# Will this change to a Trainium2 kernel pass its check?

The kernel runs 3 model parts in a row (internlm, longf, tinymoe) on the 8 cores of one Trainium2 chip. It is written with Tile and Bass and kept as a source tree under src/, which a build step joins into one file. The check builds it, runs it in the instruction-level simulator with the race detector on, and compares the outputs with a reference. The source before the change passes.

## The change

~~~diff
--- a/src/internlm/gather.py
+++ b/src/internlm/gather.py
@@ -17,14 +17,21 @@
     g, s = k.nc.gpsimd, k.s
     for arm in g.switch_core_id(n=IDS):
         signal(g, arm, 0, getattr(s, f"{name}{rank(arm)}"), s.sts)
-def hear_sp(k, names):
-    sp, s = k.nc.sync, k.s
-    for arm in sp.switch_core_id(n=IDS):
+def spin(k):
+    g = k.nc.gpsimd
+    for _ in range(20):
+        for arm in g.switch_core_id(n=IDS):
+            for _ in range(8):
+                g.nop()
+def hear_pool(k, names):
+    g, s = k.nc.gpsimd, k.s
+    for arm in g.switch_core_id(n=IDS):
         if rank(arm) == 0:
             for name in names:
                 for r in range(8):
-                    sp.wait_ge(getattr(s, f"{name}{r}"), 1)
-                    sp.nop()
+                    g.wait_ge(getattr(s, f"{name}{r}"), 1)
+                    g.memset(k.t.tb, 0.0).then_inc(s.mk, 1)
+                    g.wait_ge(s.mk, 8 * names.index(name) + r + 1)
 def sent_pool(k):
     k.nc.gpsimd.wait_ge(k.s.x1s, 8 * GROUP * (8 + 2 * 4))
 
--- a/src/internlm/plan.py
+++ b/src/internlm/plan.py
@@ -14,7 +14,7 @@
     "x": (A, (128, 5, 2048), BF), "wq": (A + 20480, (128, 16, 256), BF), "wk": (A + 28672, (128, 16, 128), BF), "wv": (A + 32768, (128, 16, 128), BF),
     "wo": (B, (128, 16, 1024), BF), "mixT": (B + 32768, (128, 8, 2, 160), BF),
 }
-LOCAL = "con sq tx xe acc rp ra ve kt ke sc mx ex rc nm pt te pv me oo ys nt nv zy".split()
+LOCAL = "mk con sq tx xe acc rp ra ve kt ke sc mx ex rc nm pt te pv me oo ys nt nv zy".split()
 REMOTE = ["x1r0", "x1r1", "y0c", "y0r"] + [f"{n}{r}" for n in ("pa", "pb", "pc") for r in range(8)]
 SENT = ["x1s", "y0cs", "y0s", "sts"]
 def load(k):
--- a/src/schedule.py
+++ b/src/schedule.py
@@ -14,7 +14,6 @@
     lplan.load_big(k)
     lplan.load_small(k)
     mplan.load_small(k)
-    gather.hear_sp(k, ("pa", "pb", "pc"))
 def attention_pe(k):
     turn.pe(k, 0)
     turn.pe(k, 1)
@@ -126,6 +125,11 @@
     for n in range(3):
         output.dve(k, n)
 def attention_pool(k):
+    gather.tell(k, "pa")
+    gather.spin(k)
+    gather.tell(k, "pb")
+    k.nc.gpsimd.wait_ge(k.s.sts, 2)
+    gather.hear_pool(k, ("pa", "pb"))
     consts.pool(k)
     project.sums(k, 0, k.nc.gpsimd)
     project.sums(k, 1, k.nc.gpsimd)
@@ -136,7 +140,6 @@
     gather.pool(k, 2)
     gather.pool(k, 3)
     gather.pool(k, 4)
-    gather.tell(k, "pa")
     deliver.credit_pool(k)
     handover.pool(k)
     gather.sent_pool(k)
@@ -179,11 +182,7 @@
 def longf_pool(k):
     handover.sent_pool(k)
     deliver.pool(k)
-    k.nc.gpsimd.wait_ge(k.s.lk, 1)
-    gather.tell(k, "pb")
     scatter.pool(k)
-    gather.tell(k, "pc")
-    k.nc.gpsimd.wait_ge(k.s.sts, 3)
 def mlp_sp(k):
     mplan.load_pieces(k, 0, 6)
 def mlp_pe(k):
~~~

## Review

The diff moves the signals pa and pb in src/schedule.py, drops pc, and removes hear_sp from src/internlm/gather.py, which waited on all three from the sync engine. The first question is what the functions of src/internlm/gather.py do, and which engine the remote increments use.

~~~text
$ cat -n src/internlm/gather.py | sed -n '1,60p'
1	from src.common.exchange import send, signal
2	from src.common.routes import IDS, order, rank, to_any
3	from src.internlm.config import FIRST, GROUP, OWN, tile_of
4	def pool(k, i):
5	    g, t, s = k.nc.gpsimd, k.t, k.s
6	    g.wait_ge(s.me, GROUP * (i + 1))
7	    for arm in g.switch_core_id(n=IDS):
8	        for peer in order(rank(arm)):
9	            for h in range(GROUP):
10	                to = t.mixT[:, rank(arm), h]
11	                if i == 0:
12	                    lo = 128 * h + FIRST * (tile_of(peer) - 1)
13	                    send(g, to_any(arm, peer), to[:, 0:FIRST], t.mine[:, 0, lo : lo + FIRST], s.x1r0, s.x1s)
14	                elif i == tile_of(peer):
15	                    send(g, to_any(arm, peer), to[:, FIRST:OWN], t.mine[:, i, 128 * h : 128 * h + 128], s.x1r1, s.x1s)
16	def tell(k, name):
17	    g, s = k.nc.gpsimd, k.s
18	    for arm in g.switch_core_id(n=IDS):
19	        signal(g, arm, 0, getattr(s, f"{name}{rank(arm)}"), s.sts)
20	def hear_sp(k, names):
21	    sp, s = k.nc.sync, k.s
22	    for arm in sp.switch_core_id(n=IDS):
23	        if rank(arm) == 0:
24	            for name in names:
25	                for r in range(8):
26	                    sp.wait_ge(getattr(s, f"{name}{r}"), 1)
27	                    sp.nop()
28	def sent_pool(k):
29	    k.nc.gpsimd.wait_ge(k.s.x1s, 8 * GROUP * (8 + 2 * 4))
~~~

The lines show that tell sends one signal to core 0 on the semaphore named by the sender's rank, counted in sts, and that hear_sp waits on each semaphore on sync. The new hear_pool writes k.t.tb and increments s.mk. The question is where tb, mk, pa, pb, pc, sts, REMOTE, SENT and LOCAL are set and used over the whole of src/.

~~~text
$ grep -rnE '\btb\b|\bmk\b|\bsts\b|"p[abc]"|\bp[abc][0-7]?\b|REMOTE|SENT|LOCAL|def signal|hear_sp|\btell\(' src
src/tinymoe/reduce.py:17:    k.nc.scalar.copy(k.t.part[:, 512 * b : 512 * b + 512], k.bank[b][0:TOKENS]).then_inc(k.s.pa, 1)
src/tinymoe/reduce.py:20:    for sem, value, peers in ((s.pd, 1, range(0, 2)), (s.pa, 1, range(2, 5)), (s.pd, 2, range(5, 8))):
src/tinymoe/reduce.py:32:    dve.tensor_tensor(t.tb, t.s1[:, 0], t.s1[:, 1], ALU.add).then_inc(su, 1)
src/tinymoe/reduce.py:38:        send(g, to_any(arm, 0), t.y2[:, SLICE * me : SLICE * me + SLICE], t.tb, s.x7r, s.x7s)
src/tinymoe/layer.py:73:    tb = pools.keep.tile([T, 192], BF, name="mtb")
src/tinymoe/layer.py:74:    nc.vector.tensor_copy(tb[:], tot[:])
src/tinymoe/layer.py:77:        send_all(nc, "y2", lambda me: [(0, k.y2[:, 192 * me : 192 * me + 192], tb[:])], recv, sent, lambda me: 0 if me else CORES)
src/tinymoe/plan.py:12:    "tb": (R4 + 9952, (96, 192), BF), "diag": (R2 + 3712, (96, 5, 96), BF),
src/tinymoe/plan.py:15:LOCAL = "gp gq rq xs hp hw mg mu sl sb hd dw yy pd pa su zy2".split()
src/tinymoe/plan.py:16:REMOTE = ["x5r", "x6r", "x7r"]
src/tinymoe/plan.py:17:SENT = ["x5s", "x6s", "x7s"]
src/main.py:33:    sems = {n: tc.alloc_semaphore(n, fresh=True) for n in internlm.REMOTE + longf.REMOTE + tinymoe.REMOTE}
src/main.py:34:    sems |= {n: tc.alloc_semaphore(n) for n in internlm.LOCAL + longf.LOCAL + tinymoe.LOCAL + internlm.SENT + longf.SENT + tinymoe.SENT}
src/schedule.py:17:    gather.hear_sp(k, ("pa", "pb", "pc"))
src/schedule.py:139:    gather.tell(k, "pa")
src/schedule.py:183:    gather.tell(k, "pb")
src/schedule.py:185:    gather.tell(k, "pc")
src/schedule.py:186:    k.nc.gpsimd.wait_ge(k.s.sts, 3)
src/internlm/plan.py:17:LOCAL = "con sq tx xe acc rp ra ve kt ke sc mx ex rc nm pt te pv me oo ys nt nv zy".split()
src/internlm/plan.py:18:REMOTE = ["x1r0", "x1r1", "y0c", "y0r"] + [f"{n}{r}" for n in ("pa", "pb", "pc") for r in range(8)]
src/internlm/plan.py:19:SENT = ["x1s", "y0cs", "y0s", "sts"]
src/internlm/gather.py:16:def tell(k, name):
src/internlm/gather.py:19:        signal(g, arm, 0, getattr(s, f"{name}{rank(arm)}"), s.sts)
src/internlm/gather.py:20:def hear_sp(k, names):
src/common/routes.py:10:    there = PhysicalAddress.from_phys(int(arm) - arm.pa.phys + logical_to_physical_core_id(arm.logical - rank(arm) + peer))
src/common/routes.py:11:    return there.pnc, there.rid, get_fabric().get_dma_mask(arm.pa.rid, int(arm.pa.se_id), there.rid, int(there.se_id))
src/common/exchange.py:5:def signal(g, arm, peer, recv, sent):
src/longf/handover.py:4:from src.longf.config import LOCAL_TILE
src/longf/handover.py:11:            to, here = to_any(arm, peer), LOCAL_TILE[peer // 4]
src/longf/handover.py:21:        halves = sum(tile_of(rank(arm)) in here for here in LOCAL_TILE)
src/longf/config.py:11:LOCAL_TILE = ({1: 0, 2: 1, 3: 2}, {4: 0, 3: 1, 2: 2})
src/longf/config.py:12:LOCAL_TOKEN = (0, 64, 128, 192, 128, 192, 0, 64)
src/longf/layer.py:61:            for j, mk in masks:
src/longf/layer.py:62:                nc.tensor.matmul(s[:, 128 * j : 128 * j + 128], k.ident[:], mk[:], start=False, stop=mk is masks[-1][1])
src/longf/plan.py:18:LOCAL = "bb lk lq ld la lo st pr rs ct xb xf xt xv up ge dn dc dd zz yb zy1".split()
src/longf/plan.py:19:REMOTE = ["x2r0", "x2r1", "x2r2", "x2o", "x3r", "x4r", "x4b", "y1c", "y1r"]
src/longf/plan.py:20:SENT = ["x2s", "x3s", "x4s", "y1cs", "y1s"]
src/longf/scatter.py:3:from src.longf.config import FIRST_UNIT, HEADS, LOCAL_TOKEN, UNITS
src/longf/scatter.py:10:            lo = LOCAL_TOKEN[peer]
~~~

The grep showed the placed tile tb in src/tinymoe/plan.py:12 at R4 + 9952 and in src/tinymoe/reduce.py:32 and 38, a local name tb for another tile in src/tinymoe/layer.py:73-77, and the semaphores allocated in src/main.py:33-34, REMOTE ones with fresh=True. Hazards named: the memset of tb landing on another live tile in R4; the two signals and the sts wait; the unused pc semaphores; the queue order on gpsimd. The question is how src/main.py places tiles and semaphores.

~~~text
$ cat -n src/main.py | sed -n '1,60p'
1	from types import SimpleNamespace
2	from src import schedule
3	from src.common import arena, consts, stream
4	from src.internlm import plan as internlm
5	from src.longf import plan as longf
6	from src.tinymoe import plan as tinymoe
7	EIGHT = ("core_a", "core_b", "hbm")
8	FOUR = ("core_b", "hbm")
9	def input_shard_spec():
10	    return {
11	        **{f"internlm_{n}": (None, EIGHT) for n in ("w_q", "w_k", "w_v")},
12	        **{f"longf_{n}": (None, FOUR) for n in ("w_q", "w_k", "w_v", "w_up")}, "longf_w_down": (FOUR, None),
13	        **{f"longf_{n}": (FOUR,) for n in ("b_q", "b_k", "b_v", "b_up")},
14	        **{f"tinymoe_{n}": (EIGHT, None, None) for n in ("w_gate", "w_up", "w_down")}, "tinymoe_gates": (None, EIGHT),
15	    }
16	def section(k, name, begun, outputs, programs):
17	    k.t.used.clear()
18	    done = {}
19	    with k.tc.tile_critical(name=name, done=done):
20	        if begun:
21	            k.nc.sync.nop().then_inc(begun, 1)
22	        for program in programs:
23	            program(k)
24	        if begun:
25	            done[begun, 1] = [k.every, *(k.t.tensors[n] for n in sorted(k.t.used - set(outputs)))]
26	        done.update({(sem, 1): [k.t.tensors[n]] for n, sem in outputs.items()})
27	def tile_stack_internlm_longf_tinymoe_kernel(tc, ins, outs):
28	    nc = tc.nc
29	    k = SimpleNamespace(nc=nc, tc=tc, ins=ins, outs=outs)
30	    k.ring, k.big = stream.semaphores(tc)
31	    k.t = arena.place(nc, {**consts.PLACES, **internlm.PLACES, **longf.PLACES, **tinymoe.PLACES})
32	    k.bank, k.bank16, k.every = arena.banks(nc)
33	    sems = {n: tc.alloc_semaphore(n, fresh=True) for n in internlm.REMOTE + longf.REMOTE + tinymoe.REMOTE}
34	    sems |= {n: tc.alloc_semaphore(n) for n in internlm.LOCAL + longf.LOCAL + tinymoe.LOCAL + internlm.SENT + longf.SENT + tinymoe.SENT}
35	    sems |= {n: tc.alloc_semaphore(n) for n in ("go1", "go2", "go3", "go4", "y0d", "y1d", "y2d")}
36	    k.s = SimpleNamespace(**sems)
37	    section(k, "attention", k.s.go1, {}, schedule.ATTENTION)
38	    section(k, "longf", k.s.go2, {}, schedule.LONGF)
39	    section(k, "arrival", None, {"y0": k.s.y0d}, schedule.ARRIVAL)
40	    nc.sync.dma_start(outs[0].rearrange("(i p) n -> p i n", p=128), k.t.y0)
41	    section(k, "mlp", k.s.go3, {}, schedule.MLP)
42	    section(k, "experts", k.s.go4, {"y1": k.s.y1d, "y2": k.s.y2d}, schedule.EXPERTS)
43	    for h in range(2):
44	        nc.scalar.dma_start(outs[1].rearrange("(r t) (h n) -> h t r n", t=64, h=2)[h], k.t.y1[64 * h : 64 * h + 64])
45	    nc.sync.dma_start(outs[2][:], k.t.y2)
~~~

The grep pointed to src/tinymoe/plan.py:12 for the tile tb and src/tinymoe/plan.py:15 for the local semaphores of tinymoe, its own pa among them. Hazard: the new memset of tb at the start of attention_pool may share bytes with a tile of another layer. The question is which tiles of this file lie at R4, and how tinymoe tiles are sized.

~~~text
$ cat -n src/tinymoe/plan.py | sed -n '1,50p'
1	from src.common import stream
2	from src.common.arena import R1, R2, R4, SLOTS
3	from src.common.routes import EIGHT
4	from src.common.types import BF, F32
5	from src.longf.config import BIGS
6	from src.tinymoe.config import CHUNKS, LOAD_GATES, PIECES, SOURCES, WIDTH
7	PLACES = {
8	    "h": (R1 + 41600, (128, 3, 12, 32), BF), "y2": (R1 + 7808, (96, 1536), BF), "part": (R2 + 3712, (96, 1536), F32),
9	    "sg": (R2 + 19072, (128, 2, 4, 96), F32), "hid3": (R2 + 12928, (128, 2, 4, 96), BF), "s1": (R2 + 35200, (96, 4, 192), F32),
10	    "got": (R4, (96, 8, 192), F32), "gm": (R4 + 6400, (128, 12), BF), "gt": (R4 + 6432, (96, 5), BF),
11	    "gtf": (R4 + 6464, (96, 5), F32), "gb": (R4 + 6496, (128, 5, 96), F32), "xn": (R4 + 8416, (128, 384), BF), "hown": (R4 + 9184, (128, 12, 32), BF),
12	    "tb": (R4 + 9952, (96, 192), BF), "diag": (R2 + 3712, (96, 5, 96), BF),
13	    **{f"piece{j}": (SLOTS[j % len(SLOTS)], (128, 4, 1536) if kind == "down" else (128, 12, 512), BF) for j, (kind, _) in enumerate(PIECES)},
14	}
15	LOCAL = "gp gq rq xs hp hw mg mu sl sb hd dw yy pd pa su zy2".split()
16	REMOTE = ["x5r", "x6r", "x7r"]
17	SENT = ["x5s", "x6s", "x7s"]
18	def room(k, j):
19	    s = k.s
20	    if j == 0:
21	        return [(s.lk, 3), (s.lq, 3)]
22	    if j < 3:
23	        return [(s.lo, 1)]
24	    if j < 5:
25	        return [(s.oo, 3), (s.up, 1)]
26	    if j < 6:
27	        return [(s.zz, 1)]
28	    entered = [(s.x5r, EIGHT * SOURCES)]
29	    if j < 9:
30	        return [(s.lo, 1), (s.up, 3), (s.dn, 2), *entered]
31	    return [(s.mg, 1), (s.mu, 1), (s.mg, 2), (s.mu, 2), (s.dw, 1), (s.mg, 3)][j - 9 : j - 8]
32	def load_small(k):
33	    stream.small(k.nc, k.ring, LOAD_GATES, [(k.t.gt, k.ins["tinymoe_gates"][:]), (k.t.gm, k.ins["tinymoe_g_m"].rearrange("(p c) -> p c", c=CHUNKS))])
34	def load_pieces(k, lo, hi):
35	    loads = []
36	    for j in range(lo, hi):
37	        kind, e = PIECES[j]
38	        dst, src = getattr(k.t, f"piece{j}"), k.ins["tinymoe_w_" + kind][e]
39	        if kind == "down":
40	            src = src.rearrange("(f p) n -> p f n", p=128)
41	            parts = [(dst[:, :, lo : lo + 512], src[:, :, lo : lo + 512]) for lo in range(0, WIDTH, 512)]
42	        else:
43	            src = src.rearrange("(p c) n -> p c n", c=CHUNKS)
44	            parts = [(dst[:, c : c + 4], src[:, c : c + 4]) for c in range(0, CHUNKS, 4)]
45	        loads.append((parts, room(k, j)))
46	    stream.large(k.nc, k.big, BIGS + lo, loads)
~~~

The lines of both files show tb as (96, 192) BF at R4 + 9952, so 384 bytes in each partition, and sections whose used tiles are kept in k.t.used. Hazard: another tile over R4 + 9952 to R4 + 10336. From R4 in src/tinymoe/plan.py:2 and 12, the question is which tiles lie at or near R4, and how R4 and the other bases are defined.

~~~text
$ grep -rnE '\b(R4|R3|R2|R1|SLOTS|A|B)\b.*(=|\+)|\(R4' src
src/tinymoe/plan.py:8:    "h": (R1 + 41600, (128, 3, 12, 32), BF), "y2": (R1 + 7808, (96, 1536), BF), "part": (R2 + 3712, (96, 1536), F32),
src/tinymoe/plan.py:9:    "sg": (R2 + 19072, (128, 2, 4, 96), F32), "hid3": (R2 + 12928, (128, 2, 4, 96), BF), "s1": (R2 + 35200, (96, 4, 192), F32),
src/tinymoe/plan.py:10:    "got": (R4, (96, 8, 192), F32), "gm": (R4 + 6400, (128, 12), BF), "gt": (R4 + 6432, (96, 5), BF),
src/tinymoe/plan.py:11:    "gtf": (R4 + 6464, (96, 5), F32), "gb": (R4 + 6496, (128, 5, 96), F32), "xn": (R4 + 8416, (128, 384), BF), "hown": (R4 + 9184, (128, 12, 32), BF),
src/tinymoe/plan.py:12:    "tb": (R4 + 9952, (96, 192), BF), "diag": (R2 + 3712, (96, 5, 96), BF),
src/tinymoe/plan.py:13:    **{f"piece{j}": (SLOTS[j % len(SLOTS)], (128, 4, 1536) if kind == "down" else (128, 12, 512), BF) for j, (kind, _) in enumerate(PIECES)},
src/internlm/plan.py:7:    "gain": (R1, (128, 16), BF), "cs": (R1 + 32, (128, 2, 5, 64), BF), "ssq": (R1 + 1312, (128, 8), F32), "rms": (R1 + 1344, (128, 8), F32),
src/internlm/plan.py:8:    "lnv": (R1 + 1376, (128, 8), F32), "stat": (R1 + 1408, (128, 16, 4), F32), "rot": (R1 + 1664, (128, 2, 4, 3, 64), F32),
src/internlm/plan.py:9:    "qk": (R1 + 7808, (128, 2, 3, 128), BF), "qkT": (R1 + 9344, (128, 3, 640), BF), "v": (R1 + 13184, (128, 5, 128), BF), "hT": (R1 + 14464, (128, 2, 16, 128), BF),
src/internlm/plan.py:10:    "p": (R1 + 22656, (128, 2, 640), BF), "pn": (R1 + 25216, (128, 2, 640), BF), "pT": (R1 + 27776, (128, 2, 640), BF),
src/internlm/plan.py:11:    "mine": (R1 + 30336, (128, 5, 256), BF), "xo": (R1 + 32896, (128, 1024), BF), "xo0": (R1 + 34944, (32, 1024), BF),
src/internlm/plan.py:12:    "yT": (R1 + 36992, (128, 8, 128), BF), "yT0": (R1 + 39040, (128, 8, 32), BF), "yn": (R1 + 39552, (128, 1024), BF), "yn0": (R1 + 30336, (32, 1024), BF),
src/internlm/plan.py:13:    "junk": (R4, (128, 2048), BF), "y0": (R1 + 1664, (128, 5, 2048), BF),
src/internlm/plan.py:14:    "x": (A, (128, 5, 2048), BF), "wq": (A + 20480, (128, 16, 256), BF), "wk": (A + 28672, (128, 16, 128), BF), "wv": (A + 32768, (128, 16, 128), BF),
src/internlm/plan.py:15:    "wo": (B, (128, 16, 1024), BF), "mixT": (B + 32768, (128, 8, 2, 160), BF),
src/common/arena.py:3:R1 = CONST + 2880
src/common/arena.py:4:R2 = R1 + 43904
src/common/arena.py:5:R4 = R2 + 41504
src/common/arena.py:6:A = R4 + 10336
src/common/arena.py:8:B = A + 3 * PIECE
src/common/arena.py:9:C = B + 37888
src/common/arena.py:11:SLOTS = [zone + n * PIECE for zone in (A, B, C) for n in range(3)]
src/longf/plan.py:7:    "q": (R2, (128, 2, 256), BF), "kk": (R2 + 1024, (128, 2, 384), BF), "vv": (R2 + 2560, (128, 3, 192), BF),
src/longf/plan.py:8:    "lx": (R2 + 3712, (128, 3, 2, 3, 128), BF), "lown": (R2 + 8320, (128, 2, 3, 64), BF), "lmix": (R2 + 9088, (64, 3, 256), BF),
src/longf/plan.py:9:    "mixo": (R2 + 10624, (128, 6, 64), BF), "tmp": (R2 + 11392, (128, 384), F32), "x1": (R2 + 12928, (128, 384), F32),
src/longf/plan.py:10:    "x1b": (R2 + 14464, (128, 384), BF), "x1T": (R2 + 15232, (128, 3, 2, 64), BF), "xg": (R2 + 16000, (128, 4, 3, 2, 64), BF), "hid": (R2 + 19072, (128, 6, 256), BF),
src/longf/plan.py:11:    "part2": (R2 + 22144, (128, 2, 768), F32), "got2": (R2 + 28288, (128, 4, 384), F32),
src/longf/plan.py:12:    "y1b": (R2 + 34432, (128, 384), BF), "rows": (R2 + 35200, (128, 1536), BF), "vec": (R2 + 38272, (128, 4, 384), BF),
src/longf/plan.py:13:    "bqk": (R2 + 41344, (128, 4), BF), "bqf": (R2 + 41376, (128, 4), F32), "bn": (R2 + 41408, (128, 6), F32), "mv": (R2 + 41440, (128, 2), F32),
src/longf/plan.py:14:    "ln": (R2 + 41472, (128, 8), F32),
src/longf/plan.py:16:    "wu": (C + 16128, (128, 6, 768), BF), "wd": (C + 25344, (128, 6, 768), BF), "y1": (R1 + 1664, (128, 8, 384), BF),
~~~

The file src/tinymoe/plan.py takes R4 from src/common/arena.py, and src/main.py:31-32 places tiles and banks with the same module. The question is what address each base has, how far each region goes, and whether place refuses overlaps or tracks a tile that is touched.

~~~text
$ cat -n src/common/arena.py | sed -n '1,60p'
1	from src.common.types import BF, F32
2	CONST = 16512
3	R1 = CONST + 2880
4	R2 = R1 + 43904
5	R4 = R2 + 41504
6	A = R4 + 10336
7	PIECE = 12288
8	B = A + 3 * PIECE
9	C = B + 37888
10	assert C + 3 * PIECE <= 229344
11	SLOTS = [zone + n * PIECE for zone in (A, B, C) for n in range(3)]
12	BANKS = {
13	    0: "x transposed (chunks 0..7); internlm output, blocks 0..2 and 6, 7; y0 of tile 0 turned back; longf output and down; expert sum",
14	    1: "x transposed (chunks 8..15); q/k transposed of tiles 3, 4; weights of unit 9; internlm output, blocks 3..5; y0 turned back; longf down; expert sum",
15	    2: "q/k/v, even tiles; scores of unit 9; longf k of tiles 2, 0; weights of odd longf units; longf up; expert sum",
16	    3: "q/k/v, odd tiles; scores of unit 9; longf q/v of tiles 2, 0; mix of odd longf units; longf up; gate, even",
17	    4: "q/k transposed of tiles 0..2, weights of a unit transposed; x1 transposed; up, even",
18	    5: "scores, even units (unit 8 takes 5 and 6); longf k of tile 1; longf up; gate, odd",
19	    6: "scores, odd units; longf q/v of tile 1; norms; longf down; up, odd",
20	    7: "mix of a unit; gates of the expert layer; longf down; selected rows",
21	}
22	class Places:
23	    def __init__(self, tensors):
24	        self.tensors, self.used = tensors, set()
25	    def __getattr__(self, name):
26	        self.used.add(name)
27	        return self.tensors[name]
28	def place(nc, places):
29	    return Places({n: nc.alloc_sbuf_tensor_at(n, list(shape), dtype, offset=at)[:] for n, (at, shape, dtype) in places.items()})
30	def banks(nc):
31	    every = nc.alloc_psum_tensor("banks", [128, 8, 512], F32)
32	    return [every[:, b] for b in range(8)], [every[:, b].bitcast(BF) for b in range(8)], every[:]
~~~

The lines close one hazard: tb ends at R4 + 9952 + 384 = R4 + 10336 = A, hown ends at R4 + 9184 + 768 = R4 + 9952, and junk ends at R4 + 4096, so these do not overlap it; src/longf/plan.py:15 was not shown. From signal in src/internlm/gather.py:1, the question is how many times it raises sts and what it transfers.

~~~text
$ cat -n src/common/exchange.py | sed -n '1,60p'
1	from src.common.routes import for_signal
2	def send(g, to, out, in_, recv, sent):
3	    pid, rid, mask = to
4	    g.remote_dma(out, in_, recv, sent, pid, rid, mask)
5	def signal(g, arm, peer, recv, sent):
6	    pid, rid, mask = for_signal(arm, peer)
7	    g.remote_sem_update(recv, sent, pid, rid, mask)
~~~

The allocation in src/main.py:33 gives fresh=True to the semaphores in REMOTE, pa and pb among them, and the change moves those signals to the start of the kernel. The question is what fresh means in lib/concourse.

~~~text
$ grep -rnE '\bfresh\b|fresh_sem|def alloc_semaphore|def switch_core_id' lib/concourse
(library or docs, not printed)
~~~

The diff hunks at lines 14, 126 and 136 to 186 of src/schedule.py change the order on sync and gpsimd. The question is what stands before and after hear_sp on sync.

~~~text
$ cat -n src/schedule.py | sed -n '1,80p'
1	from src.common import consts, warm
2	from src.internlm import attend, deliver, gather, heads, norm, output, plan, project, turn
3	from src.longf import attend as lattend
4	from src.longf import finish, handover, mlp, parts, scatter
5	from src.longf import output as loutput
6	from src.longf import plan as lplan
7	from src.longf import project as lproject
8	from src.tinymoe import down, enter, experts, gates, reduce
9	from src.tinymoe import plan as mplan
10	def attention_sp(k):
11	    plan.load(k)
12	    lplan.load_heads(k)
13	    plan.load_output(k)
14	    lplan.load_big(k)
15	    lplan.load_small(k)
16	    mplan.load_small(k)
17	    gather.hear_sp(k, ("pa", "pb", "pc"))
18	def attention_pe(k):
19	    turn.pe(k, 0)
20	    turn.pe(k, 1)
21	    project.pe(k, 0, 0, 16)
22	    project.pe(k, 1, 0, 8)
23	    turn.pe(k, 2)
24	    project.pe(k, 1, 8, 16)
25	    for i in range(2, 5):
26	        u = 2 * (i - 2)
27	        project.pe(k, i, 0, 3)
28	        if u:
29	            attend.mix_pe(k, u - 1)
30	        heads.pe(k, i - 2)
31	        project.pe(k, i, 3, 8)
32	        attend.scores_pe(k, u)
33	        attend.scores_pe(k, u + 1)
34	        if i < 4:
35	            turn.pe(k, i + 1)
36	        project.pe(k, i, 8, 12)
37	        if i == 4:
38	            heads.pe(k, 3)
39	        attend.turn_pe(k, u)
40	        project.pe(k, i, 12, 16)
41	        attend.mix_pe(k, u)
42	        attend.turn_pe(k, u + 1)
43	    attend.scores_pe(k, 6)
44	    attend.scores_pe(k, 7)
45	    attend.mix_pe(k, 5)
46	    heads.pe(k, 4)
47	    attend.turn_pe(k, 6)
48	    attend.scores_pe(k, 8)
49	    attend.scores_pe(k, 9)
50	    attend.mix_pe(k, 6)
51	    attend.turn_pe(k, 7)
52	    attend.mix_pe(k, 7)
53	    attend.turn_pe(k, 8)
54	    attend.turn_pe(k, 9)
55	    attend.mix_pe(k, 8)
56	    attend.mix_pe(k, 9)
57	    for n in range(3):
58	        output.pe(k, n)
59	    deliver.pe(k)
60	def attention_act(k):
61	    k.nc.scalar.preload_act_table_set("natural_log_exp_and_others")
62	    norm.act(k, 0)
63	    norm.act(k, 1)
64	    norm.act(k, 2)
65	    project.value_act(k, 0)
66	    for i in range(2, 5):
67	        u = 2 * (i - 2)
68	        heads.act(k, i - 2)
69	        project.value_act(k, i - 1)
70	        if i < 4:
71	            norm.act(k, i + 1)
72	        attend.exp_act(k, u)
73	        attend.exp_act(k, u + 1)
74	        if i == 4:
75	            heads.act(k, 3)
76	        attend.turned_act(k, u)
77	        attend.turned_act(k, u + 1)
78	    attend.exp_act(k, 6)
79	    attend.exp_act(k, 7)
80	    project.value_act(k, 4)
~~~

The lines of src/common/exchange.py:5-7 show one remote_sem_update for each tell, with recv and sts; lib/concourse/tile_rust.pyi:734-748 says that fresh takes an id outside a poison set. Lines 10-17 show hear_sp last among the sync loads. The open hazard is two signals in flight: which rules for remote_sem_update do the docs print?

~~~text
$ grep -rnE 'remote_sem_update|[Ff]resh(=True| id| sem)|(before|until) (a |the |every |its )?(peer|core|receiver)[^.]*(start|began|begun|reset|clear)|start skew|barrier' docs
(library or docs, not printed)
~~~

The docs line that names remote_sem_update, docs/trainium-docs/programming-models/02-tile.md:87, concerns listing a tile in the signal that lets other cores write to it. From the diff, gpsimd also loses wait_ge(s.lk, 1) ahead of scatter.pool. The question is which waits src/longf/scatter.py places itself before it reads its source or sends.

~~~text
$ cat -n src/longf/scatter.py | sed -n '1,50p'
1	from src.common.exchange import send
2	from src.common.routes import IDS, order, rank, to_near
3	from src.longf.config import FIRST_UNIT, HEADS, LOCAL_TOKEN, UNITS
4	def pool(k):
5	    g, t, s = k.nc.gpsimd, k.t, k.s
6	    g.wait_ge(s.me, FIRST_UNIT + UNITS)
7	    for arm in g.switch_core_id(n=IDS):
8	        me = rank(arm)
9	        for peer in order(me)[::2]:
10	            lo = LOCAL_TOKEN[peer]
11	            for h in range(HEADS):
12	                head = HEADS * (me % 4) + h
13	                send(g, to_near(arm, peer), t.mixo[64 * (head % 2) : 64 * (head % 2) + 64, head // 2], t.lmix[:, h, lo : lo + 64], s.x3r, s.x3s)
~~~

The lines show scatter.pool waiting on s.me at FIRST_UNIT + UNITS before its sends of lmix; the producer behind that count was not read, so the lost lk wait remains partly open. The grep showed src/tinymoe/reduce.py:32 and 38 as writer and reader of tb. The question is which waits and sends order them after the start of gpsimd's stream, and what admits the y2 send to core 0.

~~~text
$ cat -n src/tinymoe/reduce.py | sed -n '1,60p'
1	from src.common.exchange import send
2	from src.common.routes import CORES, EIGHT, IDS, SIXTEEN, order, rank, to_any
3	from src.common.types import ALU
4	from src.longf.config import HEADS
5	from src.tinymoe.config import SLICE, TOKENS
6	def clear_pool(k):
7	    k.nc.gpsimd.memset(k.t.y2, 0.0).then_inc(k.s.zy2, 1)
8	    k.nc.gpsimd.wait_ge(k.s.zy2, 1)
9	def copy_dve(k, b):
10	    if b == 0:
11	        k.nc.vector.wait_ge(k.s.x3s, SIXTEEN * 4 * HEADS)
12	    k.nc.vector.wait_ge(k.s.yy, b + 1)
13	    k.nc.vector.tensor_copy(k.t.part[:, 512 * b : 512 * b + 512], k.bank[b][0:TOKENS]).then_inc(k.s.pd, 1)
14	def copy_act(k, b):
15	    k.nc.scalar.wait_ge(k.s.x3s, SIXTEEN * 4 * HEADS)
16	    k.nc.scalar.wait_ge(k.s.yy, b + 1)
17	    k.nc.scalar.copy(k.t.part[:, 512 * b : 512 * b + 512], k.bank[b][0:TOKENS]).then_inc(k.s.pa, 1)
18	def scatter_pool(k):
19	    g, t, s = k.nc.gpsimd, k.t, k.s
20	    for sem, value, peers in ((s.pd, 1, range(0, 2)), (s.pa, 1, range(2, 5)), (s.pd, 2, range(5, 8))):
21	        g.wait_ge(sem, value)
22	        for arm in g.switch_core_id(n=IDS):
23	            for peer in (p for p in order(rank(arm)) if p in peers):
24	                send(g, to_any(arm, peer), t.got[:, rank(arm)], t.part[:, SLICE * peer : SLICE * peer + SLICE], s.x6r, s.x6s)
25	def add_dve(k):
26	    dve, t, su = k.nc.vector, k.t, k.s.su
27	    dve.wait_ge(k.s.x6r, EIGHT * CORES)
28	    dve.tensor_tensor(t.s1, t.got[:, 0:4], t.got[:, 4:8], ALU.add).then_inc(su, 1)
29	    dve.wait_ge(su, 1)
30	    dve.tensor_tensor(t.s1[:, 0:2], t.s1[:, 0:2], t.s1[:, 2:4], ALU.add).then_inc(su, 1)
31	    dve.wait_ge(su, 2)
32	    dve.tensor_tensor(t.tb, t.s1[:, 0], t.s1[:, 1], ALU.add).then_inc(su, 1)
33	def finish_pool(k):
34	    g, t, s = k.nc.gpsimd, k.t, k.s
35	    g.wait_ge(s.su, 3)
36	    for arm in g.switch_core_id(n=IDS):
37	        me = rank(arm)
38	        send(g, to_any(arm, 0), t.y2[:, SLICE * me : SLICE * me + SLICE], t.tb, s.x7r, s.x7s)
39	    for arm in g.switch_core_id(n=IDS):
40	        if rank(arm) < 3:
41	            g.wait_ge(s.x5s, EIGHT * CORES)
42	        if rank(arm) == 0:
43	            g.wait_ge(s.x7r, EIGHT * CORES)
44	    g.clobber_nop([g.lower_ap(t.y2)])
45	    g.nop().then_inc(s.y2d, 1)
46	    g.wait_ge(s.x6s, EIGHT * CORES)
47	    g.wait_ge(s.x7s, EIGHT)
~~~

The lines of src/tinymoe/reduce.py show tb written only behind x6r and su waits, and the x7 send behind su at 3. No hazard read so far fires. Left open, as likely harmless: src/longf/plan.py:15, the producer of lk and me, the semaphore total with mk added, and how remote_sem_update behaves at kernel start. The question is whether the changed kernel passes the check.

## Verdict

1. The change sends pa and pb at the head of gpsimd's stream, drops pc and hear_sp, and lets core 0 hear both on gpsimd, with a memset of tb after each wait.
2. Memory: tb covers R4 + 9952 to R4 + 9952 + 384 = R4 + 10336, which is A (src/common/arena.py:6). hown ends at R4 + 9184 + 768 = R4 + 9952 and junk at R4 + 4096. src/longf/plan.py:15 was not read; an overlap there is unlikely.
3. Order on tb: each memset raises mk and gpsimd waits for it, up to 16. The later writer (src/tinymoe/reduce.py:27-32) waits for x6r, which counts sends that gpsimd issues later (lines 18-24), core 0's own likely among them.
4. Counts: pa0 to pb7 are separate semaphores, one per sender and signal. Each tell passes sts once, so 2 is likely the total. The tinymoe semaphore pa has another name.
5. Blocking: core 0 waits for peers whose gpsimd has the nops and the first signal ahead of those signals, so no cycle appears.
6. Lost waits: scatter.pool still waits for me (src/longf/scatter.py:6). hear_sp waited only on core 0, so sync elsewhere already ran without it.
7. The risk that weighs most is the signal at kernel start, before any other exchange. It stays open: the semaphores are fresh and distinct, so it likely comes out harmless.

Forecast: passes.

## The check

~~~text
tile_stack_internlm_longf_tinymoe.py: 38 modules, 1466 lines
Relative error of output 0 in the simulator: 3.439e-03
Relative error of output 1 in the simulator: 5.620e-03
Relative error of output 2 in the simulator: 6.655e-03
1 passed
~~~

## What the pass rests on

The result shows that the kernel passes, with errors of 3.439e-03, 5.620e-03 and 6.655e-03, but not why. Candidates for the resting place are the bytes of tb, apart from junk at R4, and the wait on mk. The question, from src/internlm/plan.py:13, is which instructions write junk or load x.

~~~text
$ grep -rnE '\bjunk\b|t\.x\b|\.every\b|def (load|act)\(|"y0"' src/internlm
src/internlm/turn.py:10:    chunks = t.x[:, i].rearrange("t (p c) -> t c p", c=CHUNKS)
src/internlm/norm.py:5:def act(k, i):
src/internlm/norm.py:10:    a.activation(t.junk, t.x[:, i], ACT.Square, accum_out=t.ssq[:, i : i + 1]).then_inc(sq, 1)
src/internlm/layer.py:21:        junk = pools.work.tile([128, D], BF, name="junk")
src/internlm/layer.py:23:        nc.scalar.activation(junk[:], xt[:], ACT.Square, accum_out=rms[:])
src/internlm/layer.py:85:    k.y0 = pools.keep.tile([128, NT, D], BF, name="y0", tag="y")
src/internlm/layer.py:109:    with tc.tile_critical(name="y0"):
src/internlm/layer.py:110:        send_all(nc, "y0", lambda me: [(0, k.y0[:, i, 256 * me : 256 * me + 256], k.yn[:, i]) for i in range(NT)], recv, sent, lambda me: 0 if me else NT * CORES)
src/internlm/plan.py:13:    "junk": (R4, (128, 2048), BF), "y0": (R1 + 1664, (128, 5, 2048), BF),
src/internlm/plan.py:20:def load(k):
src/internlm/plan.py:22:    x = [(t.x[:, i], ins["internlm_x"][128 * i : 128 * i + 128, :]) for i in range(TILES)]
src/internlm/attend.py:7:    two = k.every[:, 5:7] if g == 0 else k.every[:, 2:4]
src/internlm/deliver.py:21:def act(k):
src/internlm/heads.py:17:def act(k, i):
~~~

The lines show src/internlm/norm.py:10 writing all of junk on the engine a, from x, and raising sq. That writer starts early, at tile 0. Whether a memset by gpsimd over the same bytes is reported depends on the detector. The question is where lib/concourse judges races.

~~~text
$ grep -rnE 'RaceCondition|[Hh]appens.before|vector.?clock|write.after.write|same.engine.*race|race.*same.engine' lib/concourse
(library or docs, not printed)
~~~

The grep before showed the write of junk at src/internlm/norm.py:10 on an engine named a. The question is which engine a is, which waits stand before that activation, and whether it waits for anything that gpsimd raises after hear_pool in attention_pool, such as the constants semaphore con.

~~~text
$ cat -n src/internlm/norm.py | sed -n '1,40p'
1	from src.common.consts import EPS
2	from src.common.stream import RING
3	from src.common.types import ACT
4	from src.internlm.config import LOAD_X, WIDTH
5	def act(k, i):
6	    a, t, sq, j = k.nc.scalar, k.t, k.s.sq, LOAD_X[i]
7	    if i == 0:
8	        a.wait_ge(k.s.con, EPS)
9	    a.wait_ge(k.ring[j % RING], 16 * (j // RING + 1))
10	    a.activation(t.junk, t.x[:, i], ACT.Square, accum_out=t.ssq[:, i : i + 1]).then_inc(sq, 1)
11	    a.wait_ge(sq, 3 * i + 1)
12	    a.activation(t.lnv[:, i : i + 1], t.ssq[:, i : i + 1], ACT.Ln, scale=1.0 / WIDTH, bias=t.eps6).then_inc(sq, 1)
13	    a.wait_ge(sq, 3 * i + 2)
14	    a.activation(t.rms[:, i : i + 1], t.lnv[:, i : i + 1], ACT.Exp, scale=-0.5).then_inc(sq, 1)
~~~

The grep pointed to lib/concourse/race_detector.pyi:41-54 and 141 for the races. src/internlm/norm.py:6 shows the engine is scalar, and lines 7-8 that tile 0 waits for con at EPS, likely raised by consts.pool behind hear_pool, so junk would be ordered after the memsets. A sync load of x carries no such wait so far. How does the detector judge unordered DMA writes?

~~~text
$ cat -n lib/concourse/race_detector.pyi | sed -n '36,115p'
(library or docs, not printed)
~~~

In src/internlm/plan.py:20-22, load moves internlm_x into x tile by tile. The question is which engine queues those loads, in what order, and whether anything that gpsimd raises stands ahead of them.

~~~text
$ cat -n src/internlm/plan.py | sed -n '1,45p'
1	from src.common import stream
2	from src.common.arena import A, B, R1, R4
3	from src.common.routes import IDS, rank
4	from src.common.types import BF, F32
5	from src.internlm.config import BIG_O, CHUNKS, FIRST, LOAD_XO, TILES, columns_of, tile_of
6	PLACES = {
7	    "gain": (R1, (128, 16), BF), "cs": (R1 + 32, (128, 2, 5, 64), BF), "ssq": (R1 + 1312, (128, 8), F32), "rms": (R1 + 1344, (128, 8), F32),
8	    "lnv": (R1 + 1376, (128, 8), F32), "stat": (R1 + 1408, (128, 16, 4), F32), "rot": (R1 + 1664, (128, 2, 4, 3, 64), F32),
9	    "qk": (R1 + 7808, (128, 2, 3, 128), BF), "qkT": (R1 + 9344, (128, 3, 640), BF), "v": (R1 + 13184, (128, 5, 128), BF), "hT": (R1 + 14464, (128, 2, 16, 128), BF),
10	    "p": (R1 + 22656, (128, 2, 640), BF), "pn": (R1 + 25216, (128, 2, 640), BF), "pT": (R1 + 27776, (128, 2, 640), BF),
11	    "mine": (R1 + 30336, (128, 5, 256), BF), "xo": (R1 + 32896, (128, 1024), BF), "xo0": (R1 + 34944, (32, 1024), BF),
12	    "yT": (R1 + 36992, (128, 8, 128), BF), "yT0": (R1 + 39040, (128, 8, 32), BF), "yn": (R1 + 39552, (128, 1024), BF), "yn0": (R1 + 30336, (32, 1024), BF),
13	    "junk": (R4, (128, 2048), BF), "y0": (R1 + 1664, (128, 5, 2048), BF),
14	    "x": (A, (128, 5, 2048), BF), "wq": (A + 20480, (128, 16, 256), BF), "wk": (A + 28672, (128, 16, 128), BF), "wv": (A + 32768, (128, 16, 128), BF),
15	    "wo": (B, (128, 16, 1024), BF), "mixT": (B + 32768, (128, 8, 2, 160), BF),
16	}
17	LOCAL = "mk con sq tx xe acc rp ra ve kt ke sc mx ex rc nm pt te pv me oo ys nt nv zy".split()
18	REMOTE = ["x1r0", "x1r1", "y0c", "y0r"] + [f"{n}{r}" for n in ("pa", "pb", "pc") for r in range(8)]
19	SENT = ["x1s", "y0cs", "y0s", "sts"]
20	def load(k):
21	    nc, t, ins = k.nc, k.t, k.ins
22	    x = [(t.x[:, i], ins["internlm_x"][128 * i : 128 * i + 128, :]) for i in range(TILES)]
23	    by_chunk = lambda n: ins["internlm_" + n].rearrange("(p c) n -> p c n", c=CHUNKS)
24	    w = [(dst[:, 8 * h : 8 * h + 8], by_chunk(n)[:, 8 * h : 8 * h + 8]) for h in range(2) for dst, n in ((t.wq, "w_q"), (t.wk, "w_k"), (t.wv, "w_v"))]
25	    by_tile = lambda n: ins["internlm_" + n].rearrange("(i p) e -> p i e", p=128)
26	    gain = (t.gain, ins["internlm_g_a"].rearrange("(p c) -> p c", c=CHUNKS))
27	    turn = [(t.cs[:, 0], by_tile("cos")), (t.cs[:, 1], by_tile("sin"))]
28	    stream.small(nc, k.ring, 0, [*x[0:2], gain, *w, x[2], *turn, *x[3:5]])
29	    for j in range(LOAD_XO - 3, LOAD_XO + 1):
30	        nc.sync.wait_ge(k.ring[j % stream.RING], 16 * (j // stream.RING))
31	    for arm in nc.sync.switch_core_id(n=IDS):
32	        me = rank(arm)
33	        rows = [(t.xo, 128 * tile_of(me), 128), (t.xo0, FIRST * (tile_of(me) - 1), FIRST)]
34	        own = [(dst[:, to : to + n], ins["internlm_x"][r : r + m, lo : lo + n]) for dst, r, m in rows for lo, to, n in columns_of(me)]
35	        for j, (dst, src) in enumerate(own, LOAD_XO - 3):
36	            nc.sync.dma_start(dst, src).then_inc(k.ring[j % stream.RING], 16)
37	def load_output(k):
38	    nc, src = k.nc, k.ins["internlm_w_o"].rearrange("(c p) n -> p c n", p=128)
39	    for arm in nc.sync.switch_core_id(n=IDS):
40	        for j in BIG_O:
41	            (lo, to, n), (lo2, to2, n2) = columns_of(rank(arm))
42	            for a, b, m in ((lo, to, n), (lo2, to2, n2 // 2), (lo2 + n2 // 2, to2 + n2 // 2, n2 // 2)):
43	                nc.sync.dma_start(k.t.wo[:, 4 * j : 4 * j + 4, b : b + m], src[:, 4 * j : 4 * j + 4, a : a + m]).then_inc(k.big[j % stream.BIG], 16)
~~~

The detector lines name an engine's clock that a remote DMA takes along to the cores where it lands, but do not print how unordered DMA writes are judged. src/internlm/plan.py:22 and 28 show that x[:, 0] is the first load of the small stream, on sync by the call order in src/schedule.py:10-11, and no wait on a gpsimd semaphore appears in load itself. The question is whether the memset passes when it targets x instead of tb.

The safety rests on the choice of tb as the scratch of hear_pool and on the wait on mk after each memset: its 384 bytes at R4 + 9952 end at A, the write at src/tinymoe/reduce.py:32 stands behind the wait on x6r, which counts sends that gpsimd issues after the memsets, and the send at line 38 stands behind su. With x[:, 0] as the target, gpsimd zeroes bytes that the first load writes. The waits on pa, pb and mk order nothing against that load. The memset and the DMA write should then be an unordered pair on core 0, worker 1.

~~~diff
--- a/src/internlm/gather.py
+++ b/src/internlm/gather.py
@@ -30,7 +30,7 @@
             for name in names:
                 for r in range(8):
                     g.wait_ge(getattr(s, f"{name}{r}"), 1)
-                    g.memset(k.t.tb, 0.0).then_inc(s.mk, 1)
+                    g.memset(k.t.x[:, 0, 0:192], 0.0).then_inc(s.mk, 1)
                     g.wait_ge(s.mk, 8 * names.index(name) + r + 1)
 def sent_pool(k):
     k.nc.gpsimd.wait_ge(k.s.x1s, 8 * GROUP * (8 + 2 * 4))
~~~

The run should fail with a data race, a RaceCondition on worker 1, between the gpsimd memset on x and the DMA that loads tile 0 of x; wrong values in output 0 are the less likely result.

~~~text
tile_stack_internlm_longf_tinymoe.py: 38 modules, 1466 lines
E   concourse.bass_interp.WorkerRaceCondition: Worker process crashed during simulation: 1 (exit code 1)
E   Worker 1 raised bass_rust.RaceCondition: Single-core race (core 0)
E   WRITE(timed_kernel/x_129) without proper synchronization with prior op WRITE(timed_kernel/x_129) which is Pool instruction #5, but this WRITE is only synchronized with Pool instructions through #4. The current op is SDMA packets on HWDGE queue of SP (qSPDynamicHW) engines 0,1,2,3,4,5,6,7,8,9,10,11,12,13,14,15 (#0 on engine 0).
E   Prior Instruction I-26182 :  PL Memset wait:S[pa0]>=1 out=[dt.bfloat16@timed_kernel/x_129_set:[[10240, 128], [1, 192]]] mode=Const constant=0  update:S[mk]++1 layer=timed_kernel
E   Current Instruction I-198 :  SP DMACopy out=[dt.bfloat16@timed_kernel/x_129_set:[[10240, 128], [1, 2048]]] in=[dt.bfloat16@internlm_x_set:[[2048, 128], [1, 2048]]] queue=qSPDynamicHW mode=Copy oob_is_err=True cce_op=AluOpType.bypass single_packet=False ant_dge_precooked=True  update:S[ring0]+=16 layer=timed_kernel
E   Prior WRITE AP: PhysicalAccessPattern(ap=[[10240, 128], [1, 192]], offset=0, dtype=dt.bfloat16, dynamic_ap_info=None, memref='timed_kernel/x_129', memsetref='timed_kernel/x_129_set', shape_register=None, bass_ap=None)
E   Current WRITE AP: PhysicalAccessPattern(ap=[[10240, 128], [1, 2048]], offset=0, dtype=dt.bfloat16, dynamic_ap_info=None, memref='timed_kernel/x_129', memsetref='timed_kernel/x_129_set', shape_register=None, bass_ap=None)
E   Shadow view of prior WRITE:5
E   Shadow view of current WRITE:6
E   Prior Instruction Traceback:
E     File "test_sim_stack_internlm_longf_tinymoe.py", line 1161, in test_tile_stack_internlm_longf_tinymoe
E       _rtest()
E     File "test_sim_stack_internlm_longf_tinymoe.py", line 867, in test_tile_stack_internlm_longf_tinymoe
E       _ret = tile_stack_internlm_longf_tinymoe_kernel(tc, ins, outs)
E     File "src/main.py:37, in tile_stack_internlm_longf_tinymoe_kernel
E       section(k, "attention", k.s.go1, {}, schedule__ATTENTION)
E     File "src/main.py:23, in section
E       program(k)
E     File "src/schedule.py:132, in schedule__attention_pool
E       internlm_gather__hear_pool(k, ("pa", "pb"))
E     File "src/internlm/gather.py:33, in internlm_gather__hear_pool
E       g.memset(k.t.x[:, 0, 0:192], 0.0).then_inc(s.mk, 1)
E   Current Instruction Traceback:
E     File "test_sim_stack_internlm_longf_tinymoe.py", line 1161, in test_tile_stack_internlm_longf_tinymoe
E       _rtest()
E     File "test_sim_stack_internlm_longf_tinymoe.py", line 867, in test_tile_stack_internlm_longf_tinymoe
E       _ret = tile_stack_internlm_longf_tinymoe_kernel(tc, ins, outs)
E     File "src/main.py:37, in tile_stack_internlm_longf_tinymoe_kernel
E       section(k, "attention", k.s.go1, {}, schedule__ATTENTION)
E     File "src/main.py:23, in section
E       program(k)
E     File "src/schedule.py:11, in schedule__attention_sp
E       internlm_plan__load(k)
E     File "src/internlm/plan.py:28, in internlm_plan__load
E       common_stream__small(nc, k.ring, 0, [*x[0:2], gain, *w, x[2], *turn, *x[3:5]])
E     File "src/common/stream.py:8, in common_stream__small
E       nc.sync.dma_start(dst, src).then_inc(ring[j % common_stream__RING], 16)
E   caused by RuntimeError: in instruction I-198: OpDebugInfo(OpDebugInfoData { op_name: None, tensorizer_id: None, filename: Some("tile_stack_internlm_longf_tinymoe.py"), lineno: Some(346), bass_funcname: Some("common_stream__small"), kernel_name: Some("test_tile_stack_internlm_longf_tinymoe:timed_kernel"), 
1 failed
~~~

## Why

In the changed kernel, hear_pool in src/internlm/gather.py has core 0's gpsimd zero tb after each wait on pa and pb. tb ends at R4 + 10336, where x begins, and add_dve in src/tinymoe/reduce.py writes tb behind waits on x6r and su. That kernel passed. With only the memset's target changed to x[:, 0, 0:192], worker 1 raised RaceCondition: the load of x on the SP queue was synchronized with Pool instructions through #4, while the memset was #5. This bears out that the target matters. The runs do not isolate which wait orders tb's later write, the role of mk or sts, or the early signals. In these runs the early memset held on tb, whose later writer waits for x6r, and failed on x, whose first load was not ordered after it.

Read before the verdict: src/internlm/gather.py:1-60, src/main.py:1-60, src/tinymoe/plan.py:1-50, src/common/arena.py:1-60, src/common/exchange.py:1-60, src/schedule.py:1-80, src/longf/scatter.py:1-50, src/tinymoe/reduce.py:1-60.
